# Will this change to a Trainium2 kernel pass its check?

The kernel runs 3 model parts in a row (olmo, olmoed, whisper) on the 8 cores of one Trainium2 chip. It is written with Tile and Bass and kept as a source tree under src/, which a build step joins into one file. The check builds it, runs it in the instruction-level simulator with the race detector on, and compares the outputs with a reference. The source before the change passes.

## The change

~~~diff
--- a/src/common/products.py
+++ b/src/common/products.py
@@ -14,6 +14,9 @@
 def transposes(k, ps, blocks, ident=None):
     for j, block in enumerate(blocks):
         k.nc.tensor.transpose(ps[:, j], block, k.c.ident[:] if ident is None else ident)
+def transposed(k, out, ps, blocks, copy, ident=None):
+    transposes(k, ps, blocks, ident)
+    copy(out, ps[:])
 def identity_products(k, ps, blocks, first=True, last=True):
     for j, block in enumerate(blocks):
         k.nc.tensor.matmul(ps[:, j], block, k.c.ident[:], start=first and j == 0, stop=last, skip_group_check=True)
--- a/src/common/program.py
+++ b/src/common/program.py
@@ -24,6 +24,9 @@
         ts = [self.tile(f"{name}{i}", shape, dtype, area) for i in range(n)]
         setattr(self, name, ts)
         return ts
+    def maps(self, *names):
+        for name in names:
+            setattr(self, name, {})
     def bank(self, at, shape=(128, 512), dtype=F32, name="ps"):
         return self.banks.tile(at, list(shape), dtype, name)
     def turn(self, shape, dtype=F32):
--- a/src/common/stream.py
+++ b/src/common/stream.py
@@ -12,6 +12,9 @@
     return vector[:].unsqueeze(0)
 def by_partition(weight):
     return weight[:, :].rearrange("(p k) n -> p k n", p=P)
+def weight_load(k, name, area, piece=None):
+    src = by_partition(k.ins[name])
+    return Load((k.tile(name, list(src.shape), area=area), src), piece=piece)
 class Stream:
     def __init__(self, tc):
         self.tc, self.nc, self.count = tc, tc.nc, 0
--- a/src/olmo/attention.py
+++ b/src/olmo/attention.py
@@ -1,6 +1,6 @@
 from src.common.isa import AF, ALU, BF, F32, P
 from src.common.norms import inv_rms
-from src.common.products import contract, copies, transposes
+from src.common.products import contract, copies, transposed
 from src.common.softmax import exponents, normalize, row_max
 from src.olmo.config import CW, D, E, EPS, H, SM_SCALE, tokens
 def qk_scales(k, bank):
@@ -19,8 +19,7 @@
     return kh
 def heads_T(k, src, dst, i, bank, copy):
     ps = k.bank(bank, [P, H, P], BF, "ht")
-    transposes(k, ps, [src[:, h * E : (h + 1) * E] for h in range(H)])
-    copy(dst[:, :, tokens(i)], ps[:])
+    transposed(k, dst[:, :, tokens(i)], ps, [src[:, h * E : (h + 1) * E] for h in range(H)], copy)
 def open_scores(k, i, banks):
     k.sc[i] = [k.bank(b, [P, (i + 1) * P], F32, "sc") for b in banks]
     for ps in k.sc[i]:
@@ -44,8 +43,7 @@
     k.pts[i] = [k.tile(f"pts{i}{h}", [P, n, P], area="over", at=6.5 + i / 2 + h * n / 4) for h in range(H)]
     for h, t in enumerate(k.pts[i]):
         ps = k.bank(banks[h], [P, n, P], BF, "pt")
-        transposes(k, ps, [k.pn[i][:, h, tokens(r)] for r in range(n)])
-        k.nc.vector.tensor_copy(t[:], ps[:])
+        transposed(k, t[:], ps, [k.pn[i][:, h, tokens(r)] for r in range(n)], k.nc.vector.tensor_copy)
 def send_mix(k, i, banks):
     mt = k.tile(f"mixT{i}", [P, H, P], area="over", at=10 + i / 2)
     for h, copy in enumerate(copies(k, "AD")):
--- a/src/olmo/ffn.py
+++ b/src/olmo/ffn.py
@@ -10,10 +10,11 @@
     for t in ts:
         for m in ms:
             for j in range(2):
-                k.nc.tensor.matmul(k.gu[m][:, j, cols], gate_up_weight(k, j, t, m), k.x2T[:, t, cols], start=m in k.gu_fresh, stop=t == KT - 1, skip_group_check=True)
+                gate_up_step(k, j, t, m, cols, start=m in k.gu_fresh)
                 k.gu_fresh.discard(m)
-def gate_up_weight(k, j, t, m):
-    return k.wgu[j, t // 2][:, t % 2, m * P : (m + 1) * P]
+def gate_up_step(k, j, t, m, cols=slice(0, T), start=False):
+    weight = k.wgu[j, t // 2][:, t % 2, m * P : (m + 1) * P]
+    return k.nc.tensor.matmul(k.gu[m][:, j, cols], weight, k.x2T[:, t, cols], start=start, stop=t == KT - 1, skip_group_check=True)
 def finish_hidden(k, ts):
     nc = k.nc
     k.hT = [k.tile(f"hT{m}", [P, T], area="over", at=8 + m / 2) for m in range(FT)]
@@ -24,7 +25,7 @@
             last = m == FT - 1
             for t in ts:
                 for j in range(2):
-                    mm = nc.tensor.matmul(k.gu[m][:, j, :], gate_up_weight(k, j, t, m), k.x2T[:, t, :], start=False, stop=t == KT - 1, skip_group_check=True)
+                    mm = gate_up_step(k, j, t, m)
             p.signal("summed", mm, [*weights, k.x2T] if last else ())
             p.wait(nc.scalar, "summed")
             if m >= 2:
--- a/src/olmo/oproj.py
+++ b/src/olmo/oproj.py
@@ -7,7 +7,8 @@
     ps = [k.bank(b, [P, P], F32, "y") for b in banks]
     for t in range(KT):
         for c in range(2):
-            nc.tensor.matmul(ps[c][:], k.mix_all[i][:, t // H, t % H, :], k.wo[:, t, c * P : (c + 1) * P], start=t == 0, stop=t == KT - 1)
+            mix, weight = k.mix_all[i][:, t // H, t % H, :], k.wo[:, t, c * P : (c + 1) * P]
+            nc.tensor.matmul(ps[c][:], mix, weight, start=t == 0, stop=t == KT - 1)
     ys = k.tile(f"ysend{i}", [P, YW], F32)
     yb = ys[:, 0:YC].bitcast(BF)
     junk = k.tile("junk", [P, P])
@@ -15,7 +16,7 @@
         nc.scalar.activation(junk[:], ps[c][:], AF.Square, accum_out=ys[:, YC + c : YC + c + 1])
         d = slice((1 - c) * P, (2 - c) * P)
         nc.vector.tensor_tensor(out=yb[:, d], in0=ps[1 - c][:], in1=k.ga[:, d], op=ALU.mult)
-    k.ys.append(ys)
+    k.ys[i] = ys
     k.ex.swap(k.y_all[i][:], ys[:], f"y{i}", repeat="R p c -> S p R c")
 def blocks(src, q):
     return [src(r)[:, i::2] for r, i in (divmod(4 * q + j, 2) for j in range(4))]
--- a/src/olmo/stages.py
+++ b/src/olmo/stages.py
@@ -1,6 +1,6 @@
 from src.common.handover import rows_to_all
 from src.common.isa import F32, P
-from src.common.products import keep_warm, keep_warm_in
+from src.common.products import copies, keep_warm, keep_warm_in
 from src.common.rope import spread_angles
 from src.olmo.attention import (
     exps, heads_T, maxima, open_scores, probabilities, probs_T, qk_scales, scale_keys, scale_queries, scores, send_mix, softmax_tiles,
@@ -27,8 +27,8 @@
     k.tile("qT", [P, H, T], area="over", at=8)
     k.tile("kT", [P, H, T], area="over", at=9)
     k.tiles("v", NT, [P, CW])
-    k.sm, k.sc, k.pr, k.pn, k.pts, k.x2ps, k.yn, k.gu, k.fs, k.gu_fresh = {}, {}, {}, {}, {}, {}, {}, {}, {}, set()
-    k.own_ss, k.ys = {}, []
+    k.maps("sm", "sc", "pr", "pn", "pts", "x2ps", "yn", "ys", "gu", "fs", "own_ss")
+    k.gu_fresh = set()
     rope_tiles(k)
 def queries_keys_values(k):
     keep_warm(k, 10, 7)
@@ -55,7 +55,7 @@
     project(k, k.vps[0], "w_v", 0, range(4, KT))
     k.nc.scalar.copy(k.v[0][:], k.vps[0][:])
 def attention(k):
-    act, dve = k.nc.scalar.copy, k.nc.vector.tensor_copy
+    act, dve = copies(k, "AD")
     keep_warm(k, 4, 0)
     qk_scales(k, 6)
     k.stream(k.gu_loads[:2], behind=k.ex.gate("ssq"), depth=DEPTH)
--- a/src/olmoed/attention.py
+++ b/src/olmoed/attention.py
@@ -1,7 +1,7 @@
 from src.common.isa import AF, ALU, BF, F32
 from src.common.constants import NEG
 from src.common.norms import inv_rms, send_sums, sum_squares
-from src.common.products import row_on_all, transposes
+from src.common.products import row_on_all, transposed
 from src.common.rope import HALF, rotate, spread_angles, tables
 from src.common.softmax import exponents, normalize
 from src.olmoed.config import DC, EPS, HD, HL, SCORE_SCALE, T
@@ -25,10 +25,9 @@
     k.tile("v", [T, HL, HD], area="early2")
     k.nc.scalar.activation(out=k.v[:].rearrange("p h e -> p (h e)"), in_=k.ps_v[:], func=AF.Copy, scale=k.rstd[:])
 def raw_scores(k):
-    ps = k.turn([HD, 2 * HL, T], BF)
-    transposes(k, ps, [k.qk[:, 2 * i : 2 * i + 2].rearrange("p w e -> p (w e)") for i in range(2 * HL)])
-    qkT = k.tile("qkT", [HD, 2 * HL, T], area="early2")
-    k.nc.vector.tensor_copy(out=qkT[:], in_=ps[:])
+    qkT, heads = k.tile("qkT", [HD, 2 * HL, T], area="early2"), [k.qk[:, 2 * i : 2 * i + 2] for i in range(2 * HL)]
+    blocks = [h.rearrange("p w e -> p (w e)") for h in heads]
+    transposed(k, qkT[:], k.turn([HD, 2 * HL, T], BF), blocks, k.nc.vector.tensor_copy)
     k.ps_s = k.turn([T, HL, T])
     for h in range(HL):
         k.nc.tensor.matmul(k.ps_s[:, h], lhsT=qkT[:, h], rhs=qkT[:, HL + h], start=True, stop=True)
@@ -51,10 +50,8 @@
         exponents(k, s[:, h], s[:, h], top[:, at], total[:, at])
     for h in range(HL):
         normalize(k, p[:, h], s[:, h], total[:, h : h + 1], total[:, h : h + 1], v)
-    ps = k.turn([T, HL, T], BF)
-    transposes(k, ps, [p[:, h] for h in range(HL)])
     pT = k.tile("pT", [T, HL, T], area="early2")
-    v.tensor_copy(out=pT[:], in_=ps[:])
+    transposed(k, pT[:], k.turn([T, HL, T], BF), [p[:, h] for h in range(HL)], v.tensor_copy)
     ps = k.turn([HD, HL, T])
     for h in range(HL):
         k.nc.tensor.matmul(ps[:, h], lhsT=k.v[:, h], rhs=pT[:, h], start=True, stop=True)
--- a/src/olmoed/down.py
+++ b/src/olmoed/down.py
@@ -1,5 +1,5 @@
 from src.common.isa import BF
-from src.common.products import copies, transposes
+from src.common.products import copies, transposed
 from src.olmoed.config import CAP, DT, T, TEAM, XC, XT
 from src.olmoed.plan import SUMS
 HALF = DT // 2
@@ -37,10 +37,8 @@
         copy(out=k.y[:, HALF * n : HALF * (n + 1)], in_=ps_y[n][:])
 def last_expert_by_token(k):
     nc, s = k.nc, slice(CAP * (XC - 1), CAP * XC)
-    ps = k.turn([128, 4, 128], BF)
-    transposes(k, ps[s], [k.hid_all[:, TEAM - 1, 128 * i + s.start : 128 * (i + 1)] for i in range(4)])
-    rows = k.tile("last_rows", [128, 4, 128], area="tail")
-    nc.vector.tensor_copy(out=rows[s], in_=ps[s])
+    rows, blocks = k.tile("last_rows", [128, 4, 128], area="tail"), [k.hid_all[:, TEAM - 1, 128 * i + s.start : 128 * (i + 1)] for i in range(4)]
+    transposed(k, rows[s], k.turn([128, 4, 128], BF)[s], blocks, nc.vector.tensor_copy)
     yield
     ps = k.turn([128, 4, T])
     for i in range(4):
--- a/src/olmoed/experts.py
+++ b/src/olmoed/experts.py
@@ -2,7 +2,7 @@
 from src.common.norms import inv_rms, sum_squares
 from src.common.order import Pipeline
 from src.common.place import of_member
-from src.common.products import copies, keep_warm, transposes
+from src.common.products import copies, keep_warm, transposed
 from src.olmoed.config import CAP, D, DT, EPS, F, T, TEAM, XC, bcast_mid
 from src.olmoed.plan import WARM
 def gathered(k, n, i, rhs, ps):
@@ -55,9 +55,7 @@
         )
     k.tile("hidT", [128, 4, 128], area="late")
     for n, copy in enumerate(copies(k, "DA")):
-        ps = k.turn([128, 2, 128], BF)
-        transposes(k, ps, [hid[:, 2 * n + i :: 4] for i in range(2)])
-        copy(out=k.hidT[:, 2 * n : 2 * n + 2], in_=ps[:])
+        transposed(k, k.hidT[:, 2 * n : 2 * n + 2], k.turn([128, 2, 128], BF), [hid[:, 2 * n + i :: 4] for i in range(2)], copy)
 def exchange_hidden(k):
     src = k.hidT[:].rearrange("p k c -> p (k c)")
     k.nc.scalar.copy(out=k.hid_all[:, of_member(k, 1, TEAM)], in_=src.unsqueeze(1))
--- a/src/olmoed/loads.py
+++ b/src/olmoed/loads.py
@@ -1,5 +1,5 @@
 from src.common.rope import angle_load
-from src.common.stream import Load, as_row, by_partition
+from src.common.stream import Load, as_row, by_partition, weight_load
 from src.olmoed.config import D, DC, DT, F, HL, KT, X, XC, XT
 def small_load(k):
     ins = k.ins
@@ -14,10 +14,6 @@
         *((k.gqk_row, k.gqk_row[:, i], as_row(ins[g])) for i, g in enumerate(("g_qn", "g_kn"))),
         (k.g_m_rows, ins["g_m"].rearrange("(c a j f) -> a c j f", c=2, a=16, j=8)),
     )
-def projection_loads(k, names):
-    return [Load((k.tile(n, [128, KT, DC], area="attn"), by_partition(k.ins[n]))) for n in names]
-def out_load(k):
-    return Load((k.tile("w_o", [128, HL, D], area="attn"), k.ins["w_o"].rearrange("(h p) c -> p h c", h=HL)))
 def gate_up_loads(k, c, names):
     loads = []
     for n in names:
@@ -37,4 +33,10 @@
             for j in range(n):
                 k.wd[x, i + j] = t[:, j]
     return loads
+def first_loads(k):
+    k.maps("w", "wd")
+    return [small_load(k), *(weight_load(k, n, "attn") for n in ("w_q", "w_k"))]
+def input_loads(k):
+    w_o = Load((k.tile("w_o", [128, HL, D], area="attn"), k.ins["w_o"].rearrange("(h p) c -> p h c", h=HL)))
+    return [weight_load(k, "w_v", "attn"), w_o, *gate_up_loads(k, 0, ("w_gate", "w_up")), *gate_up_loads(k, 1, ("w_gate",))]
 
--- a/src/olmoed/overflow.py
+++ b/src/olmoed/overflow.py
@@ -2,7 +2,7 @@
 from src.common.isa import AF, ALU, BF, F32
 from src.common.norms import inv_rms, sum_squares
 from src.common.place import of_team
-from src.common.products import contract, transposes
+from src.common.products import contract, transposed
 from src.common.stream import by_partition
 from src.olmoed.config import CAP, D, DT, EPS, F, KT, T, TEAM, XC, XT, bcast_mid
 from src.olmoed.experts import gathered
@@ -63,9 +63,7 @@
     nc.vector.scalar_tensor_tensor(
         out=hid[:], in0=pair[1][:], scalar=k.over_gate[:, e : e + 1], in1=act[:], op0=ALU.mult, op1=ALU.mult
     )
-    ps = k.turn([128, 4, T], BF)
-    transposes(k, ps, [hid[:, i::4] for i in range(4)])
     hidT = k.tile("over_hidT", [128, 4, T], area="over_b")
-    nc.vector.tensor_copy(out=hidT[:], in_=ps[:])
+    transposed(k, hidT[:], k.turn([128, 4, T], BF), [hid[:, i::4] for i in range(4)], nc.vector.tensor_copy)
     return hidT
 
--- a/src/olmoed/routing.py
+++ b/src/olmoed/routing.py
@@ -1,5 +1,5 @@
 from src.common.isa import ALU, AX, BF, F32, I32
-from src.common.products import transposes
+from src.common.products import transposed
 from src.olmoed.config import CAP, T, TEAM, X, XC, XT, bcast_lead, bcast_mid
 def assign_slots(k):
     nc, n = k.nc, XT + XC
@@ -17,9 +17,8 @@
     nc.vector.tensor_copy(out=k.tile("take_f", [T, XC * CAP], F32, "slots")[:], in_=own)
 def slots_on_partitions(k):
     flat = k.take_all[:].rearrange("p x s -> p (x s)")
-    ps = k.turn([128, TEAM, T], BF)
-    transposes(k, ps, [flat[:, r * 128 : (r + 1) * 128] for r in range(TEAM)])
-    k.nc.vector.tensor_copy(out=k.tile("put", [128, TEAM, T], area="slots")[:], in_=ps[:])
+    put, blocks = k.tile("put", [128, TEAM, T], area="slots"), [flat[:, r * 128 : (r + 1) * 128] for r in range(TEAM)]
+    transposed(k, put[:], k.turn([128, TEAM, T], BF), blocks, k.nc.vector.tensor_copy)
 def count_tokens(k):
     nc = k.nc
     mask = k.tile("count_mask", [16, 8 * X], area="early2")
--- a/src/schedule.py
+++ b/src/schedule.py
@@ -17,46 +17,43 @@
 def run(a, b, c):
     for k in (b, c):
         k.tile("x", [P, D], area="x")
+    first_layer(a, b)
+    second_layer(a, b, c)
+    third_layer(c)
+def first_layer(a, b):
     with a.ex.phase(olmo_plan.PHASE, [*olmo_plan.PHASE.tiles(a), b.x]):
-        first_layer(a, b)
-        gate = a.ex.gate("x")
+        olmo.start(a)
+        olmo.queries_keys_values(a)
+        olmo.attention(a)
+        olmo.output_projection(a)
+        olmoed_constants(b)
+        b.stream(olmoed_loads.first_loads(b))
+        olmo.hidden(a)
+        olmo.down_product(a)
+        olmo.final_rows(a, b.x)
+        b.stream(olmoed_loads.input_loads(b), behind=a.ex.gate("x"))
+def second_layer(a, b, c):
     with b.ex.phase(olmoed_plan.ROWS, olmoed_plan.ROWS.tiles(b)):
-        attention_of_second(a, b, gate)
+        olmoed.attention(b)
+        store(a, a.out[0:P, :], b.x[:])
+        store_slots(a, a.out[P:, :], a.out_all)
+        olmoed.finished_rows(b)
     shared = olmoed_plan.HIDDEN.tiles(b)
     overflow(b)
     with b.ex.phase(olmoed_plan.HIDDEN, shared):
-        experts_of_second(b, c)
-    c.stream(whisper_loads.attention_loads(c), behind=add_halves(b, b.halves, c.x))
+        olmoed.experts(b)
+        masks_on_pool(c)
+        vector_tiles(c)
+        c.stream(whisper_loads.first_loads(c))
+        down(b)
+        sums_to_all(b, b.y, b.halves)
+    c.stream(whisper_loads.input_loads(c), behind=add_halves(b, b.halves, c.x))
     store(b, b.out[:, :], c.x[:])
+def third_layer(c):
     with c.ex.phase(whisper_plan.PHASE, whisper.receive_buffers(c)):
         whisper.start(c)
         whisper.self_attention_half(c)
         whisper.cross_attention_half(c)
         whisper.last_half(c)
     store(c, c.out[:, :], c.recf[:].rearrange("t r c -> t (r c)"), c.nc.sync)
-def first_layer(a, b):
-    olmo.start(a)
-    olmo.queries_keys_values(a)
-    olmo.attention(a)
-    olmo.output_projection(a)
-    olmoed_constants(b)
-    b.stream([olmoed_loads.small_load(b), *olmoed_loads.projection_loads(b, ("w_q", "w_k"))])
-    olmo.hidden(a)
-    olmo.down_product(a)
-    olmo.final_rows(a, b.x)
-def attention_of_second(a, b, gate):
-    b.w, b.wd = {}, {}
-    b.stream([*olmoed_loads.projection_loads(b, ("w_v",)), olmoed_loads.out_load(b)], behind=gate)
-    b.stream([*olmoed_loads.gate_up_loads(b, 0, ("w_gate", "w_up")), *olmoed_loads.gate_up_loads(b, 1, ("w_gate",))])
-    olmoed.attention(b)
-    store(a, a.out[0:P, :], b.x[:])
-    store_slots(a, a.out[P:, :], a.out_all)
-    olmoed.finished_rows(b)
-def experts_of_second(b, c):
-    olmoed.experts(b)
-    masks_on_pool(c)
-    vector_tiles(c)
-    c.stream(whisper_loads.first_loads(c))
-    down(b)
-    sums_to_all(b, b.y, b.halves)
 
--- a/src/whisper/cross_attn.py
+++ b/src/whisper/cross_attn.py
@@ -10,10 +10,12 @@
     nc, QB, hT = k.nc, k.QB, hTs[1]
     qps = k.bank("S0a", name="q_ps")
     for p, at in enumerate(PAIR_AT):
-        nc.tensor.matmul(qps[:, T * p:T * p + T], k.row["b_cq"][:, at:at + 128], k.c.ones[0:1, 0:T], start=(p == 0), stop=False, skip_group_check=True)
+        bias = k.row["b_cq"][:, at:at + 128]
+        nc.tensor.matmul(qps[:, T * p:T * p + T], bias, k.c.ones[0:1, 0:T], start=(p == 0), stop=False, skip_group_check=True)
     for n, i in enumerate(READY):
         for p, at in enumerate(PAIR_AT):
-            nc.tensor.matmul(qps[:, T * p:T * p + T], k.w_cq[:, i, at:at + 128], hT[:, i, :], start=False, stop=(n == KT - 1), skip_group_check=True)
+            weight, out = k.w_cq[:, i, at:at + 128], qps[:, T * p:T * p + T]
+            nc.tensor.matmul(out, weight, hT[:, i, :], start=False, stop=(n == KT - 1), skip_group_check=True)
     k.fill.emit(PLAN["cq"])
     q3 = qps[:, 0:3 * T].rearrange("p (a t) -> p a t", a=3)
     nc.scalar.mul(QB[64:128, :, 1, :], q3[64:128, :, :], 0.125)
--- a/src/whisper/cross_kv.py
+++ b/src/whisper/cross_kv.py
@@ -38,7 +38,8 @@
             self.fill.flush()
             self.kp = [k.bank((("k0", "k1"), ("k2", "t0"))[half][p], name="k_ps") for p in range(2)]
         for p, ps in enumerate(self.kp):
-            nc.tensor.matmul(ps[:, 0:384], k.w_ck[:, i, 128 * p:128 * p + 128], self.memT[:, i, frames], start=(i == 0), stop=(i == KT - 1))
+            weight = k.w_ck[:, i, 128 * p:128 * p + 128]
+            nc.tensor.matmul(ps[:, 0:384], weight, self.memT[:, i, frames], start=(i == 0), stop=(i == KT - 1))
         if i == KT - 1:
             if half == 0:
                 vbias_columns(k, "t0")
@@ -50,7 +51,8 @@
             self.k4 = k.bank("k0", name="k4_ps")
         for i in (first, first + 1):
             for half in range(2):
-                nc.tensor.matmul(self.k4[64 * half:64 * half + 64, 0:384], k.w_ck[:, i, 256:320], self.memT[:, i, self.frames(half)], start=(i == 0), stop=(i == KT - 1))
+                out, frames = self.k4[64 * half:64 * half + 64, 0:384], self.memT[:, i, self.frames(half)]
+                nc.tensor.matmul(out, k.w_ck[:, i, 256:320], frames, start=(i == 0), stop=(i == KT - 1))
         if first == KT - 2:
             self.keys_done = True
             for half in range(2):
--- a/src/whisper/loads.py
+++ b/src/whisper/loads.py
@@ -1,30 +1,28 @@
-from src.common.stream import Load, by_partition
+from src.common.stream import Load, by_partition, weight_load
 from src.whisper.config import COLS, D, HID, KT
 from src.whisper.plan import EARLY, PLAN
 from src.whisper.vectors import gb_parts, row_parts, vbias_parts
-def weight(k, name, shape):
-    return k.tile(name, shape, area="early" if name in EARLY else "later")
-def head_weight(k, name, piece=None):
-    return Load((weight(k, name, [128, KT, 320]), by_partition(k.ins[name])), piece=piece)
+def weight(k, name, piece=None):
+    return weight_load(k, name, "early" if name in EARLY else "later", piece)
 def audio(k, tiles, piece=None):
     for t in tiles:
         k.mem_raw[t] = k.tile(f"mem_raw{t}", [128, D], area="early")
     return Load(*((k.mem_raw[t], k.ins["mem"][128 * t:128 * t + 128, :]) for t in tiles), piece=piece)
 def out_parts(k, name):
     src = k.ins[name][:, :].rearrange("(g c) n -> c g n", g=4)
-    t = weight(k, name, [128, 4, 3, COLS])
+    t = k.tile(name, [128, 4, 3, COLS], area="early" if name in EARLY else "later")
     k.nc.gpsimd.memset(t[64:128, :, 2, :], 0.0)
     cuts = ((t[:, :, 0, :], 0, 128), (t[:, :, 1, :], 128, 256), (t[0:64, :, 2, :], 256, 320))
     return [(t, out, src[lo:hi, :, :]) for out, lo, hi in cuts]
 def first_loads(k):
-    k.mem_raw = {}
-    return [Load(*gb_parts(k, "a"), *row_parts(k, "b_k", "b_v", "b_q", "b_o")), head_weight(k, "w_k")]
-def attention_loads(k):
+    k.maps("mem_raw")
+    return [Load(*gb_parts(k, "a"), *row_parts(k, "b_k", "b_v", "b_q", "b_o")), weight(k, "w_k")]
+def input_loads(k):
     return [
-        head_weight(k, "w_v"),
-        head_weight(k, "w_q"),
+        weight(k, "w_v"),
+        weight(k, "w_q"),
         Load(*gb_parts(k, "cm"), *row_parts(k, "b_cq", "b_co", "b_down"), *vbias_parts(k)),
-        head_weight(k, "w_ck"),
+        weight(k, "w_ck"),
         audio(k, (0,)),
         audio(k, (1,)),
         audio(k, (2,)),
@@ -32,11 +30,11 @@
         audio(k, (3, 4), piece=PLAN["piece"]),
     ]
 def query_loads(k):
-    return [audio(k, (5,), piece=PLAN["piece"]), head_weight(k, "w_cq", piece=PLAN["piece"])]
+    return [audio(k, (5,), piece=PLAN["piece"]), weight(k, "w_cq", piece=PLAN["piece"])]
 def value_loads(k):
-    t, src = weight(k, "w_up", [128, KT, HID]), by_partition(k.ins["w_up"])
+    t, src = k.tile("w_up", [128, KT, HID], area="later"), by_partition(k.ins["w_up"])
     up = [(t, t[:, i:i + 2, :], src[:, i:i + 2, :]) for i in range(0, KT, 2)]
-    return [head_weight(k, "w_cv"), Load(*up, *out_parts(k, "w_co"))]
+    return [weight(k, "w_cv"), Load(*up, *out_parts(k, "w_co"))]
 def down_loads(k):
     k.w_down = [k.tile(f"w_down{j}", [128, D], area="later") for j in range(5)]
     return [Load(*((t, k.ins["w_down"][128 * j:128 * j + 128, :]) for j, t in enumerate(k.w_down)))]
--- a/src/whisper/mlp.py
+++ b/src/whisper/mlp.py
@@ -23,7 +23,8 @@
     nc.scalar.preload_act_table_set("gelu_apprx_tanh_and_others")
     for n, i in enumerate(READY):
         for j, ups in enumerate(U):
-            nc.tensor.matmul(ups, k.w_up[:, i, 128 * j:128 * j + 128], hT[:, i, :], start=(n == 0 and j < 4), stop=(n == KT - 1), skip_group_check=True)
+            weight, opens = k.w_up[:, i, 128 * j:128 * j + 128], n == 0 and j < 4
+            nc.tensor.matmul(ups, weight, hT[:, i, :], start=opens, stop=(n == KT - 1), skip_group_check=True)
     for j, ups in enumerate(U):
         nc.scalar.activation(hid[:, T * j:T * j + T], ups, AF.Gelu_apprx_tanh, bias=k.vb[:, 3 + j:4 + j])
     return hid
--- a/src/whisper/self_attn.py
+++ b/src/whisper/self_attn.py
@@ -33,7 +33,8 @@
     nc, QB, ident, ones = k.nc, k.QBs, k.c.ident, k.c.ones
     s_ps, t_ps = k.bank("S1a", name="sa_ps"), k.bank("S1b", name="st_s_ps")
     s5 = s_ps[0:HALF, 0:GH * T].rearrange("q (h k) -> q h k", h=GH)
-    nc.tensor.matmul(s5[:], ident[0:HALF, 0:HALF], k.maskq[:].unsqueeze(1).to_broadcast([HALF, GH, T]), start=True, stop=False)
+    mask = k.maskq[:].unsqueeze(1).to_broadcast([HALF, GH, T])
+    nc.tensor.matmul(s5[:], ident[0:HALF, 0:HALF], mask, start=True, stop=False)
     for h in range(GH):
         p, s = head_at(h)
         nc.tensor.matmul(s5[:, h, :], QB[:, p, s, :], kT[:, p, :], start=False, stop=(h == GH - 1))
@@ -46,9 +47,11 @@
     k.gb_c, k.gb_m = gain_bias_evac(k, "cm", gb)
     tq = GH * HALF
     t5 = t_ps[0:T, 0:tq]
-    nc.tensor.matmul(t5.rearrange("k (h q) -> k h q", h=GH), ident[0:T, 0:T], k.maskk[:].unsqueeze(1).to_broadcast([T, GH, HALF]), start=True, stop=False)
+    mask = k.maskk[:].unsqueeze(1).to_broadcast([T, GH, HALF])
+    nc.tensor.matmul(t5.rearrange("k (h q) -> k h q", h=GH), ident[0:T, 0:T], mask, start=True, stop=False)
     for p in range(3):
-        nc.tensor.matmul(t5[:, 2 * HALF * p:min(2 * HALF * (p + 1), tq)], kT[:, p, :], QB[:, p, p // 2:, :].rearrange("d s t -> d (s t)"), start=False, stop=False)
+        q = QB[:, p, p // 2:, :].rearrange("d s t -> d (s t)")
+        nc.tensor.matmul(t5[:, 2 * HALF * p:min(2 * HALF * (p + 1), tq)], kT[:, p, :], q, start=False, stop=False)
     nc.tensor.matmul(t5, ones[0:HALF, 0:T], diag[:].rearrange("q h t -> q (h t)"), start=False, stop=True)
     pT = k.tile("pT_s", [T, GH, HALF], area="act")
     exponents(k, pT[:], t5.rearrange("k (h q) -> k h q", h=GH))
--- a/src/whisper/stages.py
+++ b/src/whisper/stages.py
@@ -19,7 +19,8 @@
     k.nc.vector.memset(k.recf[:], 0.0)
     return shared
 def start(k):
-    k.fill, k.gates = Fill(), {}
+    k.fill = Fill()
+    k.maps("gates")
     k.nc.scalar.preload_act_table_set("natural_log_exp_and_others")
     k.side = Side(k, "const")
     copy_x_own(k)
~~~

## Review

The diff moves the loads of w_v, w_o, w_gate and w_up from attention_of_second, outside the first phase, into the with block of olmo_plan.PHASE, and merges them from two stream calls (one gated, one not) into one gated call. This read of src/common/stream.py, where the diff adds weight_load, asks how Stream orders loads and what the behind argument does.

~~~text
$ cat -n src/common/stream.py | sed -n '1,75p'
1	from concourse import mybir
2	from src.common.isa import P
3	LANES = 8
4	class Load:
5	    def __init__(self, *parts, piece=None, queue=None):
6	        self.parts = [(p[0], p[0][:], p[1]) if len(p) == 2 else p for p in parts]
7	        self.how = {"max_dma_last_dim": piece} if piece else {}
8	        self.queue = queue
9	    def tiles(self):
10	        return list({id(t): t for t, _, _ in self.parts}.values())
11	def as_row(vector):
12	    return vector[:].unsqueeze(0)
13	def by_partition(weight):
14	    return weight[:, :].rearrange("(p k) n -> p k n", p=P)
15	class Stream:
16	    def __init__(self, tc):
17	        self.tc, self.nc, self.count = tc, tc.nc, 0
18	        self.lanes = [tc.alloc_semaphore(f"lane{n}") for n in range(LANES)]
19	    def __call__(self, loads, *, behind=None, depth=LANES, name="loads"):
20	        done, issued = {}, {}
21	        gate = behind if isinstance(behind, tuple) else None
22	        with self.tc.tile_critical(name=name, done=done) as section:
23	            for n, load in enumerate(loads):
24	                queue = load.queue or self.nc.sync
25	                if gate is not None and n == 0:
26	                    queue.wait_ge(*gate)
27	                if self.count >= depth:
28	                    before = self.lanes[(self.count - depth) % LANES]
29	                    queue.wait_ge(before, issued.get(before.num, 0))
30	                lane = self.lanes[self.count % LANES]
31	                for _, out, src in load.parts:
32	                    queue.dma_start(out=out, in_=src, **load.how).then_inc(lane, 16)
33	                issued[lane.num] = issued.get(lane.num, 0) + 16 * len(load.parts)
34	                done[lane, issued[lane.num]] = load.tiles()
35	                self.count += 1
36	        if behind is not gate:
37	            why = mybir.DependencyInfo(mybir.DependencyClass.Sync, mybir.DependencyReason.DATA)
38	            self.tc.add_manual_dep(section, behind.ins.name, why, reason="loads behind an exchange")
39	    def now(self, out, in_, queue):
40	        return queue.dma_start(out=out, in_=in_)
~~~

Stream puts a wait on a (semaphore, count) tuple ahead of the first load only, and inside tile_critical counts lane increments from zero per section. It did not show what gate returns or when it may be called. This read of src/common/exchange.py, following ex.gate and ex.phase in the schedule hunk of the diff, asks what gate returns and what phase holds and clears.

~~~text
$ cat -n src/common/exchange.py | sed -n '1,80p'
1	from contextlib import contextmanager
2	from typing import NamedTuple
3	import concourse.bass as bass
4	from src.common.isa import BF, CHIP, CORES, ENG
5	from src.common.route import ALL_ENGINES, ARMS, PORTS, Core, port_rows
6	GATHER = "R p f -> S p R f"
7	GATHER_ROWS = "R p f -> S (R p) f"
8	class Phase(NamedTuple):
9	    area: str
10	    buffers: dict
11	    sets: tuple
12	    reuse: dict = {}
13	    def tiles(self, k):
14	        return [k.tile(name, shape, *(dtype or (BF,)), area=self.area) for name, (shape, *dtype) in self.buffers.items()]
15	class Exchange:
16	    def __init__(self, tc):
17	        self.tc, self.cc, self.phases = tc, None, 0
18	    @contextmanager
19	    def phase(self, phase, shared):
20	        self.phases += 1
21	        with self.tc.collective(replica_groups=CHIP, shared_outs=[t[:] for t in shared], sems=len(phase.sets)) as self.cc:
22	            self.sems, self.reuse = dict(zip(phase.sets, self.cc.sems)), phase.reuse
23	            self.sent, self.opened, self.arrived, self.counts = {}, {}, {}, {}
24	            yield
25	    def _sem(self, name):
26	        own = self.reuse.get(name, name)
27	        if name not in self.opened:
28	            before = [n for n in self.opened if self.reuse.get(n, n) == own]
29	            between = lambda n: self.opened[n] > self.arrived[before[-1]] and n in self.arrived
30	            assert not before or any(between(n) for n in self.sent if n not in before), f"{name}: semaphore of {before[-1]} in use"
31	            self.opened[name] = len(self.opened) + len(self.arrived)
32	        return self.sems[own]
33	    def _await(self, name, inc, dsts):
34	        sem = self._sem(name)
35	        self.cc.wait_inc(sem, inc, acquire=dsts)
36	        self.arrived[name] = len(self.opened) + len(self.arrived)
37	        self.counts[name] = inc + max((n for other, n in self.counts.items() if self._sem(other) is sem), default=0)
38	    def send(self, dst, src, name, **pattern):
39	        sem, (incs, dsts) = self._sem(name), self.sent.setdefault(name, ([], []))
40	        incs.append(self.cc.remote_dma_broadcast_einops(dst, src, remote_sem=sem, **pattern))
41	        dsts.append(dst)
42	    def arrive(self, name):
43	        incs, dsts = self.sent[name]
44	        self._await(name, sum(incs), dsts)
45	    def swap(self, dst, src, name, **pattern):
46	        self.send(dst, src, name, **pattern)
47	        self.arrive(name)
48	    def gate(self, name):
49	        assert self.phases == 1, "only the first phase starts at 0"
50	        return self._sem(name).sem, self.counts[name]
51	    def _arms(self):
52	        for arm in self.tc.SwitchCoreId(engines=[ENG.Pool], n=ARMS):
53	            yield Core(arm)
54	    def to_rank0(self, slots, name):
55	        sem = self._sem(name)
56	        for core in self._arms():
57	            if core.rank:
58	                to, slot = core.peer(0), slots[:, core.rank, :]
59	                self.cc.remote_dma(slot, slots[:, 0, :], remote_sem=sem, pid=to.pid, routing_id=to.rid, dma_engine_mask=to.mask)
60	            else:
61	                total = sum(core.mask(r, 0).bit_count() for r in range(1, CORES))
62	                self.cc.wait_inc(sem, total, acquire=[slots[:, 1:, :]])
63	    def to_pair(self, moves, name, acquire):
64	        sem, share = self._sem(name), PORTS // len(moves)
65	        for core in self._arms():
66	            assert core.peer(core.rank ^ 1).mask == ALL_ENGINES
67	            dsts = [core.dst(core.rank ^ 1, dst, sem) for dst, _ in moves]
68	            masks = [((1 << share) - 1) << (share * i) for i in range(len(moves))]
69	            self.cc.remote_dma_fused([
70	                bass.RemoteDMATransfer(dma_engine_mask=mask, srcs=[bass.Src(src)], dsts=[dst])
71	                for mask, dst, (_, src) in zip(masks, dsts, moves)
72	            ])
73	        self._await(name, PORTS, acquire)
74	    def to_team(self, every, src, name, team):
75	        sem, busy = self._sem(name), 4
76	        for core in self._arms():
77	            me, pieces = core.rank % team, [[] for _ in range(PORTS)]
78	            for port in range(PORTS):
79	                for n in range(1, team):
80	                    m = (n + me) % team
~~~

gate returns a raw semaphore with a cumulative count, only in phase 1, where _sem maps a name through reuse; phase enters tc.collective with shared tiles, but those lines did not show what its exit clears. From olmo_plan.PHASE in the diff, this read of src/olmo/plan.py asks which names share the semaphore of "x" and where the areas and buffers lie.

~~~text
$ cat -n src/olmo/plan.py | sed -n '1,50p'
1	from src.common.arena import Span
2	from src.common.exchange import Phase
3	from src.common.isa import CORES, F32, P
4	from src.olmo.config import CW, H, YW
5	AREAS = {
6	    "gate_up": Span("low"),
7	    "down": Span("mid"),
8	    "x": Span("high", 0, 8),
9	    "xT": Span("high", 8, 8),
10	    "rope": Span("high", 16, 14),
11	    "rows": Span("high", 30, 2),
12	    "over": Span("turn"),
13	    "const": Span("const", 4.5, 1.25),
14	    "recv": Span("rest", 4, 26),
15	    "small": Span("rest", 30),
16	}
17	PHASE = Phase(
18	    "recv",
19	    {
20	        "y_all0": ([P, CORES, YW], F32),
21	        "y_all1": ([P, CORES, YW], F32),
22	        "y_own0": ([P, YW], F32),
23	        "y_own1": ([P, YW], F32),
24	        "ssq_all": ([4 * CORES, P], F32),
25	        "part_all0": ([P, CORES, CW],),
26	        **{f"part_all1_{n}": ([P, 512],) for n in range(4)},
27	        "mix_all0": ([P, CORES, H, P],),
28	        "mix_all1": ([P, CORES, H, P],),
29	    },
30	    sets=("ssq", "mix0", "mix1", "y1", "part13"),
31	    reuse={"y0": "ssq", "part0": "mix0", "part1": "mix1", "x": "y1", "rows1": "ssq"},
32	)
33	DEPTH = 4
~~~

The semaphore of "x" is that of "y1" with counts summed, and the first layer holds low (gate_up), mid (down), high 0 to 32 (x, xT, rope, rows), the turn area and rest from 4 on. The moved loads allocate in area "attn" and whatever gate_up_loads names. This read of src/olmoed/plan.py, whose names the diff imports, asks where "attn" and the gate and up weights lie.

~~~text
$ cat -n src/olmoed/plan.py | sed -n '1,60p'
1	from src.common.arena import Span
2	from src.common.exchange import Phase
3	from src.common.isa import CORES, F32
4	from src.olmoed.config import D, DT, F, T, TEAM
5	AREAS = {
6	    "gu0": Span("low"),
7	    "attn": Span("high"),
8	    "gu1": Span("mid", 0, 64, over=("attn",)),
9	    "const": Span("const", 5.75, 2.25),
10	    "early": Span("turn", 0, 20),
11	    "rows": Span("turn", 20, 4.5),
12	    "early2": Span("turn", 24.5),
13	    "hidden": Span("turn", 0, 12, over=("early",)),
14	    "over_a": Span("turn", 12, over=("early", "rows", "early2")),
15	    "tail": Span("turn", 12, over=("early", "rows", "early2", "over_a")),
16	    "x": Span("rest", 0, 4),
17	    "recv": Span("rest", 4, 8.5),
18	    "slots": Span("rest", 12.5, 3.5),
19	    "out": Span("rest", 16, 8),
20	    "over_b": Span("rest", 16, over=("out",)),
21	    "late": Span("rest", 16, over=("out", "over_b")),
22	}
23	TURN = (0, 1, 2, 3, 4)
24	WARM = 5
25	SUMS = (6, 7)
26	ROWS = Phase(
27	    "recv",
28	    {"st_every": ([2 * CORES, T], F32), "parts": ([128, D],), "x2": ([T, D],)},
29	    sets=("sums", "parts", "x2"),
30	)
31	OVERFLOW = Phase("over_b", {"over_every": ([128, CORES, F],)}, sets=("over",))
32	HIDDEN = Phase(
33	    "hidden",
34	    {"hid_all": ([128, TEAM, F],), "halves": ([T, CORES, DT],)},
35	    sets=("hidden", "y"),
36	)
~~~

Span attn lies at high, where the first layer has x, xT, rope and rows; gu0 lies at low over its gate_up and gu1 at mid over its down, so moved loads rewrite bytes of first-layer weights, and what orders this is not yet shown. This grep over src/common/arena.py, imported by both plans, asks how a tile placed there is made to wait for earlier occupants.

~~~text
$ grep -rnE . src/common/arena.py
1:from itertools import combinations, cycle
2:from typing import NamedTuple
3:from concourse import mybir
4:from src.common.isa import BF, F32, PSUM
5:KIB = 1024
6:ZONES = {"low": (0, 64), "mid": (64, 32), "high": (96, 32), "turn": (128, 32), "const": (160, 8), "rest": (168, 39.75)}
7:BANK_BYTES = 2048
8:class Span(NamedTuple):
9:    zone: str
10:    lo: float = 0
11:    size: float | None = None
12:    over: tuple = ()
13:    def range(self):
14:        start, whole = ZONES[self.zone]
15:        first = int((start + self.lo) * KIB)
16:        return first, first + int((whole - self.lo if self.size is None else self.size) * KIB)
17:def check_areas(layer, spans):
18:    for m, n in combinations(spans, 2):
19:        (a, b), (c, d) = spans[m].range(), spans[n].range()
20:        assert b <= c or d <= a or m in spans[n].over or n in spans[m].over, f"{layer}: areas {m} and {n} share bytes"
21:class Area:
22:    def __init__(self, pool, name, span):
23:        self.pool, self.name, self.places = pool, name, {}
24:        self.lo, self.hi = span.range()
25:        self.next = self.lo
26:    def tile(self, name, shape, dtype=BF, at=None):
27:        size = mybir.dt.size(dtype)
28:        for n in shape[1:]:
29:            size *= n
30:        size = -(-size // 32) * 32
31:        if at is not None:
32:            offset = self.lo + int(at * KIB)
33:        else:
34:            offset, room = self.places.setdefault(name, (self.next, size))
35:            assert size <= room, f"{name}: the first tile of this name was smaller"
36:            self.next = max(self.next, offset + room)
37:        assert self.lo <= offset and offset + size <= self.hi, f"{name}: area {self.name} is {offset + size - self.hi} bytes too small"
38:        return self.pool.tile(shape, dtype, name=name, tag=f"{name}_{offset}", offset=offset)
39:class Arena:
40:    def __init__(self, tc, stack):
(54 lines in all)
~~~

Arena gives each tile a fixed offset in its area and hands the occupancy question to pool.tile; input_loads now allocates w_o before w_v, so those two swap places in attn. The lines did not show how an occupied offset is waited on. This grep over lib/concourse, used by Exchange.phase and Stream, asks where the collective, tile_critical and overlap definitions stand.

~~~text
$ grep -rnE 'def (collective|tile_critical|wait_inc|tile_release|release|add_manual_dep|_.*overlap.*|.*critical.*|.*collective.*)\(|shared_outs|class .*(Collective|Critical)' lib/concourse
(library or docs, not printed)
~~~

The grep showed signatures in lib/concourse/tile_rust.pyi, tile_critical at line 849 and collective slots at 694. This grep over docs, for the tc.collective and tile_critical that Exchange.phase and Stream use, asks what is written on the exit of a collective, its semaphores and critical sections inside it.

~~~text
$ grep -rnE 'tc\.collective|tile_critical|shared_outs|acquire=|collective'"'"'s|wait_inc' docs
(library or docs, not printed)
~~~

The docs grep pointed to docs/trainium-docs/programming-models/02-tile.md: lines 80-91 speak of releases and other cores' writes, and lines 118-140 of entry waits and done maps; the exit of a collective stayed open. This read of its lines 80 to 158 asks what a section with done waits for at entry.

~~~text
$ cat -n docs/trainium-docs/programming-models/02-tile.md | sed -n '80,158p'
(library or docs, not printed)
~~~

With done, an instruction of the body is held behind earlier uses of the tensors that it accesses, and the values of listed semaphores start at the section's entry; the gate is unlisted, and sync waits for it. This grep over src asks for leftover users of the names the diff removes, readers of ys, other queues, the gate and the rows exchange.

~~~text
$ grep -rnE '\.ys\b|head_weight|projection_loads|out_load|attention_loads|gate_up_weight|\.gate\(|area="(rows|xT|rope|attn|gu0|gu1|down|gate_up|x)"|def rows_to_all|def final_rows|queue=|"rows1"|frames\b' src
src/olmoed/loads.py:6:    k.tile("g_a_rows", [16, 8, KT], area="rows")
src/olmoed/loads.py:7:    k.tile("gate_rows", [16, 8, X], area="rows")
src/olmoed/loads.py:8:    k.tile("g_m_rows", [16, 2, 8, 8], area="rows")
src/olmoed/loads.py:9:    k.tile("gqk_row", [1, 2, DC], area="rows")
src/olmoed/loads.py:17:def projection_loads(k, names):
src/olmoed/loads.py:18:    return [Load((k.tile(n, [128, KT, DC], area="attn"), by_partition(k.ins[n]))) for n in names]
src/olmoed/loads.py:19:def out_load(k):
src/olmoed/loads.py:20:    return Load((k.tile("w_o", [128, HL, D], area="attn"), k.ins["w_o"].rearrange("(h p) c -> p h c", h=HL)))
src/olmoed/loads.py:35:            t = k.tile(f"wd{x}_{i}", [128, n, DT], area="gu0", at=4 * x + i)
src/whisper/cross_attn.py:58:def weigh_frames(k, diag):
src/whisper/cross_attn.py:87:    o5, A = weigh_frames(k, diag)
src/whisper/cross_kv.py:25:    def frames(self, half):
src/whisper/cross_kv.py:36:        k, nc, frames = self.k, self.k.nc, self.frames(half)
src/whisper/cross_kv.py:41:            nc.tensor.matmul(ps[:, 0:384], k.w_ck[:, i, 128 * p:128 * p + 128], self.memT[:, i, frames], start=(i == 0), stop=(i == KT - 1))
src/whisper/cross_kv.py:46:                self.fill.later(nc.scalar.activation, self.KTp[:, p, frames], ps[:, 0:384], AF.Identity, bias=k.vb[:, p:p + 1])
src/whisper/cross_kv.py:53:                nc.tensor.matmul(self.k4[64 * half:64 * half + 64, 0:384], k.w_ck[:, i, 256:320], self.memT[:, i, self.frames(half)], start=(i == 0), stop=(i == KT - 1))
src/whisper/cross_kv.py:58:                dst = self.KTp[64:128, 2, self.frames(half)]
src/whisper/loads.py:7:def head_weight(k, name, piece=None):
src/whisper/loads.py:21:    return [Load(*gb_parts(k, "a"), *row_parts(k, "b_k", "b_v", "b_q", "b_o")), head_weight(k, "w_k")]
src/whisper/loads.py:22:def attention_loads(k):
src/whisper/loads.py:24:        head_weight(k, "w_v"),
src/whisper/loads.py:25:        head_weight(k, "w_q"),
src/whisper/loads.py:27:        head_weight(k, "w_ck"),
src/whisper/loads.py:35:    return [audio(k, (5,), piece=PLAN["piece"]), head_weight(k, "w_cq", piece=PLAN["piece"])]
src/whisper/loads.py:39:    return [head_weight(k, "w_cv"), Load(*up, *out_parts(k, "w_co"))]
src/schedule.py:19:        k.tile("x", [P, D], area="x")
src/schedule.py:22:        gate = a.ex.gate("x")
src/schedule.py:29:    c.stream(whisper_loads.attention_loads(c), behind=add_halves(b, b.halves, c.x))
src/schedule.py:43:    b.stream([olmoed_loads.small_load(b), *olmoed_loads.projection_loads(b, ("w_q", "w_k"))])
src/schedule.py:49:    b.stream([*olmoed_loads.projection_loads(b, ("w_v",)), olmoed_loads.out_load(b)], behind=gate)
src/common/handover.py:2:def rows_to_all(k, rows, x):
src/common/handover.py:12:def store(k, out, rows, queue=None):
src/common/stream.py:5:    def __init__(self, *parts, piece=None, queue=None):
src/olmo/stages.py:24:    k.tile("xT", [P, KT, T], area="xT")
src/olmo/stages.py:31:    k.own_ss, k.ys = {}, []
src/olmo/stages.py:61:    k.stream(k.gu_loads[:2], behind=k.ex.gate("ssq"), depth=DEPTH)
src/olmo/stages.py:104:    k.stream(k.gu_loads[2:] + k.down_loads, behind=k.ex.gate("y0"), depth=DEPTH)
src/olmo/stages.py:123:        k.ex.send(k.y_own[i][:], k.ys[i][:], "part0", rearrange="R (S t) c -> S (t R) c")
src/olmo/stages.py:153:def final_rows(k, next_x):
src/olmo/stages.py:165:    k.ex.to_rank0(k.out_all, "rows1")
(50 lines in all)
~~~

The grep listed definitions the diff itself rewrites for the removed names, a use of k.ys[i] at line 123 of src/olmo/stages.py, self.frames still called at cross_kv line 58, and 40 of 50 lines. This read of src/olmo/stages.py, from that line and from final_rows at 153, asks what stands between the "x" exchange and the moved section, and which tiles the first layer still sends.

~~~text
$ cat -n src/olmo/stages.py | sed -n '98,170p'
98	def output_projection(k):
99	    x_part(k, 0, (0, 1, 2, 3))
100	    keep_warm(k, 11, 7)
101	    o_project(k, 0, (4, 5))
102	    keep_warm(k, 3, 6)
103	    o_project(k, 1, (4, 5))
104	    k.stream(k.gu_loads[2:] + k.down_loads, behind=k.ex.gate("y0"), depth=DEPTH)
105	    x_part(k, 1, (6, 7, 4, 5))
106	    keep_warm_in(k, 14, k.x2ps[1, 0][:])
107	def hidden(k):
108	    y_norm(k, 0)
109	    y_part(k, 0)
110	    early, late = range(0, 4), range(4, 8)
111	    gate_up_open(k, early)
112	    gate_up(k, early, range(0, 2), slice(0, P))
113	    y_norm(k, 1)
114	    y_part(k, 1)
115	    load_own_rows(k)
116	    gate_up(k, early, range(0, 2), slice(P, T))
117	    gate_up_open(k, late)
118	    gate_up(k, late, range(0, 2))
119	    gate_up(k, range(0, 8), range(2, 14))
120	    k.nc.scalar.preload_act_table_set("silu_and_others")
121	    finish_hidden(k, range(14, KT))
122	    for i in range(NT):
123	        k.ex.send(k.y_own[i][:], k.ys[i][:], "part0", rearrange="R (S t) c -> S (t R) c")
124	def send_part0(k, n):
125	    for b in (2 * n, 2 * n + 1):
126	        cols = slice((b - 2 * n) * CW, (b - 2 * n + 1) * CW)
127	        k.ex.send(k.part_all0[b::8, :, :], k.part[0][n][:, cols], "part0", rearrange="R (S t) c -> S t R c")
128	def send_part1(k, n, name, cols=slice(0, 512)):
129	    k.ex.send(k.part_all1[n][:, cols], k.part[1][n][:, cols], name, rearrange="R (S t) f -> S (R t) f")
130	def down_product(k):
131	    k.nc.scalar.preload_act_table_set("natural_log_exp_and_others")
132	    k.tile("late", [P, 4, CW], F32, area="over", at=24)
133	    k.part = [[k.tile(f"part{i}_{n}", [P, 512], area="over", at=12 + 4 * i + n) for n in range(4)] for i in range(NT)]
134	    down_late_last(k, 0, (0, 1, 2), (0, 1, 2))
135	    for n in range(4):
136	        if n == 3:
137	            down(k, 0, n, (n,))
138	        send_part0(k, n)
139	    k.ex.arrive("part0")
140	    for n in range(2):
141	        down(k, 1, n, (5 + n,))
142	        send_part1(k, n, "part1")
143	    down(k, 1, 2, (7, 2))
144	    send_part1(k, 2, "part1")
145	    k.ex.arrive("part1")
146	    sums = add_partials(k)
147	    down(k, 1, 3, (5, 3), 0)
148	    send_part1(k, 3, "part13", slice(0, CW))
149	    square_rows(k, sums, 0)
150	    down(k, 1, 3, (5, 3), 1)
151	    send_part1(k, 3, "part13", slice(CW, 512))
152	    k.ex.arrive("part13")
153	def final_rows(k, next_x):
154	    own_sums(k, 0, 6)
155	    own_rows(k, 0)
156	    norm_and_add(k, 0, 7, k.tile("rows0", [P, CW])[:])
157	    own_sums(k, 1, 0)
158	    for n, c in ((1, 0), (2, 0), (3, 0), (3, CW)):
159	        k.nc.gpsimd.memset(k.part[1][n][0:1, c : c + 1], 0.0)
160	    k.nc.gpsimd.memset(k.out_all[0:1, 0, 0:1], 0.0)
161	    rows_to_all(k, k.rows0[:], next_x)
162	    own_rows(k, 1)
163	    square_rows(k, fold_partials(k, 1), 1)
164	    norm_and_add(k, 1, 2, k.out_all[:, 0, :])
165	    k.ex.to_rank0(k.out_all, "rows1")
~~~

Those lines show "x" leaving by rows_to_all, then own_rows and "rows1" on out_all before the moved section; the arrival of "x" itself was not shown. The hazards are low, mid and high bytes rewritten early, attn under gu1, the y1 count and sync blocking. This read of src/olmoed/loads.py, where the diff builds input_loads, asks which offsets, sizes and queues the gate and up loads have.

~~~text
$ cat -n src/olmoed/loads.py | sed -n '1,40p'
1	from src.common.rope import angle_load
2	from src.common.stream import Load, as_row, by_partition
3	from src.olmoed.config import D, DC, DT, F, HL, KT, X, XC, XT
4	def small_load(k):
5	    ins = k.ins
6	    k.tile("g_a_rows", [16, 8, KT], area="rows")
7	    k.tile("gate_rows", [16, 8, X], area="rows")
8	    k.tile("g_m_rows", [16, 2, 8, 8], area="rows")
9	    k.tile("gqk_row", [1, 2, DC], area="rows")
10	    return Load(
11	        (k.g_a_rows, ins["g_a"].rearrange("(a j f) -> a j f", a=16, j=8)),
12	        *angle_load(k, "rows", 1).parts,
13	        (k.gate_rows, ins["gates"].rearrange("(a j) f -> a j f", a=16)),
14	        *((k.gqk_row, k.gqk_row[:, i], as_row(ins[g])) for i, g in enumerate(("g_qn", "g_kn"))),
15	        (k.g_m_rows, ins["g_m"].rearrange("(c a j f) -> a c j f", c=2, a=16, j=8)),
16	    )
17	def projection_loads(k, names):
18	    return [Load((k.tile(n, [128, KT, DC], area="attn"), by_partition(k.ins[n]))) for n in names]
19	def out_load(k):
20	    return Load((k.tile("w_o", [128, HL, D], area="attn"), k.ins["w_o"].rearrange("(h p) c -> p h c", h=HL)))
21	def gate_up_loads(k, c, names):
22	    loads = []
23	    for n in names:
24	        for e in range(XC):
25	            at = 8 * e + 32 * (n == "w_up")
26	            t = k.w[n, e, c] = k.tile(f"{n}{e}_{c}", [128, 8, F], area=f"gu{c}", at=at)
27	            loads.append(Load((t, k.ins[n][e].rearrange("(c p j) f -> c p j f", c=2, j=8)[c])))
28	    return loads
29	def down_loads(k):
30	    loads = []
31	    for x in range(XT):
32	        src = by_partition(k.ins["w_down"][x])
33	        n = 4 if x < XT - 1 else 2
34	        for i in range(0, 4, n):
35	            t = k.tile(f"wd{x}_{i}", [128, n, DT], area="gu0", at=4 * x + i)
36	            loads.append(Load((t, src[:, i : i + n])))
37	            for j in range(n):
38	                k.wd[x, i + j] = t[:, j]
39	    return loads
~~~

The gate and up loads name no queue and sit at 8 KiB steps with w_gate of half 1 at the base of gu1, so four experts end at 32 KiB, the start of attn, if XC is 4. This grep over src/common asks how the pools open, who shares Stream, what copies returns, where rows_to_all awaits "x", and which queue store takes.

~~~text
$ grep -rnE 'def copies|return \[.*nc|copy|tile_pool|enter_context|release|self\.areas|Area\(|Stream\(|self\.stream|setattr|rows_to_all|\.arrive\(|\.swap\(|to_pair\(|dma_start|queue' src/common
src/common/products.py:6:def copies(k, letters):
src/common/products.py:7:    engine = {"A": k.nc.scalar.copy, "D": k.nc.vector.tensor_copy}
src/common/products.py:10:    for n, copy in enumerate(copies(k, letters)):
src/common/products.py:13:        copy(out[:, cols], ps[:])
src/common/handover.py:2:def rows_to_all(k, rows, x):
src/common/handover.py:3:    k.ex.swap(x[:], rows, "x", repeat="R (t b) c -> S (R t) (b c)", sizes={"b": 8})
src/common/handover.py:5:    k.ex.swap(halves[:], y[:], "y", repeat="R p f -> S p R f")
src/common/handover.py:12:def store(k, out, rows, queue=None):
src/common/handover.py:13:    (queue or k.nc.scalar).dma_start(out=out, in_=rows)
src/common/arena.py:41:        self.sbuf = stack.enter_context(tc.tile_pool(name="arena", bufs=1))
src/common/arena.py:42:        self.psum = stack.enter_context(tc.tile_pool(name="banks", bufs=1, space=PSUM))
src/common/arena.py:45:        return {name: Area(self.sbuf, f"{layer}.{name}", span) for name, span in spans.items()}
src/common/stream.py:5:    def __init__(self, *parts, piece=None, queue=None):
src/common/stream.py:8:        self.queue = queue
src/common/stream.py:24:                queue = load.queue or self.nc.sync
src/common/stream.py:26:                    queue.wait_ge(*gate)
src/common/stream.py:29:                    queue.wait_ge(before, issued.get(before.num, 0))
src/common/stream.py:32:                    queue.dma_start(out=out, in_=src, **load.how).then_inc(lane, 16)
src/common/stream.py:39:    def now(self, out, in_, queue):
src/common/stream.py:40:        return queue.dma_start(out=out, in_=in_)
src/common/constants.py:32:        g.tensor_copy(self.ident_f[:], self.ident[:])
src/common/rope.py:13:    k.nc.scalar.copy(k.tile("angles", [P, tiles, 2, HALF], area=area)[:], ps[:])
src/common/exchange.py:47:        self.arrive(name)
src/common/exchange.py:63:    def to_pair(self, moves, name, acquire):
src/common/program.py:9:        self.arena, self.stream, self.ex = Arena(tc, stack), Stream(tc), Exchange(tc)
src/common/program.py:15:        self.stream, self.ex, self.out = program.stream, program.ex, program.outs[out]
src/common/program.py:17:        self.areas = program.arena.areas(name, areas)
src/common/program.py:20:        t = self.areas[area].tile(name, shape, dtype, at)
src/common/program.py:21:        setattr(self, name, t)
src/common/program.py:25:        setattr(self, name, ts)
src/common/norms.py:10:    k.nc.scalar.copy(row, ps)
src/common/norms.py:11:    k.ex.swap(every, row, name, repeat=GATHER_ROWS)
~~~

The last grep showed one arena pool opened at program start, one Stream shared by the layers, copies mapping A and D to scalar.copy and vector.tensor_copy, rows_to_all sending and awaiting "x", and store defaulting to the scalar queue; return of copies was not printed. Does the check of the changed kernel agree with this reading?

## Verdict

1. Change: w_v, w_o and the gate and up loads of attention_of_second leave ROWS for olmo PHASE, as one section behind "x". The rest is mostly helper refactoring.
2. Gate: "x" shares the y1 semaphore (olmo/plan.py:31); counts sums both (exchange.py:37). rows_to_all awaits "x" (handover.py:3) before the section; "rows1" uses ssq. Gates on "ssq" and "y0" already stand inside this phase (stages.py:61, 104). Exit and clearing by later phases were not read: open, but the wait now is traced earlier.
3. Bytes: attn lies over x, xT, rope and rows; gu0 over gate_up; gu1 over down. The page says that an instruction of the body is held behind earlier uses of its own tensors, and one pool holds all SBUF tiles (arena.py:41). That this covers overlapping offsets was not read: open, yet the old placement relied on it. w_o and w_v swap places inside attn. w_gate of half 1 takes 8 KiB per expert from mid; XC was not read.
4. Lanes: listed counts start at section entry, so the merged section needs no new wait; a reused lane waits for its earlier load.
5. Blocking: these loads name no queue, so sync waits for "x", and store uses scalar by default. Scheduling ahead of other sync work was not excluded: open, unlikely.
6. Helpers: k.ys[i] keeps its reader (stages.py:123); copies maps the same functions (products.py:7).
Heaviest risk: step 3 or 5; it likely holds. Passes.

Forecast: passes.

## The check

~~~text
tile_stack_olmo_olmoed_whisper.py: 49 modules, 2226 lines
Relative error of output 0 in the simulator: 4.606e-03
Relative error of output 1 in the simulator: 5.825e-03
Relative error of output 2 in the simulator: 6.915e-03
1 passed
~~~

## What the pass rests on

The check agreed: 1 passed, relative errors 4.606e-03, 5.825e-03 and 6.915e-03. The moved section is guarded at its end by the done map of src/common/stream.py (line 34 before the change, 37 after it). The docs lines read before stopped at 158, in the list of what Tile does. This read of the same page, lines 159 to 200, asks what happens to later readers of a body tile left out of done.

~~~text
$ cat -n docs/trainium-docs/programming-models/02-tile.md | sed -n '159,200p'
(library or docs, not printed)
~~~

The page says that leaving a tensor written by the section out of done keeps the drains, with a warning; that later code which depends on what the body did with a listed tile is held until that tile's value; and that few mistakes in the part left to the kernel, true values among it, are caught, the rest ending in a race or a hang. So the true values in done at that line carry the readers of the moved tiles. This grep over src asks where w_v, w_o and k.w are read, and which other sections use a gate.

~~~text
$ grep -rnE 'k\.w_o\b|k\.w_v\b|"w_v"|"w_o"|k\.w\[|\.gate\(|behind=|DEPTH|depth=|done\[' src
src/olmoed/stages.py:32:    project(k, k.ps_v[:], k.w_v)
src/olmoed/experts.py:43:                lhsT=k.hT[2 * c + j // 4][:, j % 4, s], rhs=k.w[name, e, c][:, j, cols],
src/olmoed/config.py:21:        **shards("w_q w_k w_v", "w_o", "g_qn g_kn"),
src/olmoed/outproj.py:6:    product = lambda ps, cols: contract(k, ps, lambda h: k.mixT[:, h], lambda h: k.w_o[:, h, cols], range(HL))
src/olmoed/loads.py:22:            t = k.w[n, e, c] = k.tile(f"{n}{e}_{c}", [128, 8, F], area=f"gu{c}", at=at)
src/olmoed/loads.py:40:    w_o = Load((k.tile("w_o", [128, HL, D], area="attn"), k.ins["w_o"].rearrange("(h p) c -> p h c", h=HL)))
src/olmoed/loads.py:41:    return [weight_load(k, "w_v", "attn"), w_o, *gate_up_loads(k, 0, ("w_gate", "w_up")), *gate_up_loads(k, 1, ("w_gate",))]
src/whisper/stages.py:37:    k.stream(query_loads(k), behind=k.gates["mix"])
src/whisper/stages.py:43:    k.stream(value_loads(k), behind=k.gates["ln_c"])
src/whisper/stages.py:46:    k.stream(down_loads(k), behind=k.gates["maxima"])
src/whisper/plan.py:15:EARLY = ("w_k", "w_v", "w_q", "w_ck", "w_cq", "w_o")
src/whisper/self_attn.py:24:    contract(k, v_ps[:, 0:320], lambda i: flat[:, T * i:T * i + 128], lambda i: k.w_v[:, i, :], range(KT), first=False)
src/whisper/self_attn.py:78:    contract(k, y, mixT, lambda i: k.w_o[:, *at[i], :], range(len(at)), first=False)
src/whisper/loads.py:22:        weight(k, "w_v"),
src/whisper/loads.py:29:        Load(*out_parts(k, "w_o")),
src/schedule.py:34:        b.stream(olmoed_loads.input_loads(b), behind=a.ex.gate("x"))
src/schedule.py:50:    c.stream(whisper_loads.input_loads(c), behind=add_halves(b, b.halves, c.x))
src/common/stream.py:22:    def __call__(self, loads, *, behind=None, depth=LANES, name="loads"):
src/common/stream.py:37:                done[lane, issued[lane.num]] = load.tiles()
src/common/order.py:17:            self.done[self.sems[hop], self.count[hop]] = list(tiles)
src/olmo/stages.py:14:from src.olmo.plan import DEPTH
src/olmo/stages.py:45:    k.stream(o_loads(k), depth=DEPTH)
src/olmo/stages.py:53:    project(k, k.vps[0], "w_v", 0, range(0, 4))
src/olmo/stages.py:55:    project(k, k.vps[0], "w_v", 0, range(4, KT))
src/olmo/stages.py:61:    k.stream(k.gu_loads[:2], behind=k.ex.gate("ssq"), depth=DEPTH)
src/olmo/stages.py:65:    project(k, k.vps[1], "w_v", 1, range(0, 5))
src/olmo/stages.py:80:    project(k, k.vps[1], "w_v", 1, range(5, 11))
src/olmo/stages.py:89:    project(k, k.vps[1], "w_v", 1, range(11, KT))
src/olmo/stages.py:104:    k.stream(k.gu_loads[2:] + k.down_loads, behind=k.ex.gate("y0"), depth=DEPTH)
src/olmo/plan.py:33:DEPTH = 4
src/olmo/loads.py:6:from src.olmo.plan import DEPTH
src/olmo/loads.py:16:    for n, m in enumerate(("w_q", "w_k", "w_v")):
src/olmo/loads.py:17:        src, k.w[m] = k.ins[m].rearrange("(h p k) n -> h p k n", p=P, k=8), {}
src/olmo/loads.py:21:            k.w[m] |= {8 * h + j: t[:, j, :] for j in range(8)}
src/olmo/loads.py:23:    k.stream([x_loads[0], *small, w_loads[0], x_loads[1], *w_loads[1:]], depth=DEPTH + len(small))
src/olmo/loads.py:25:    return [Load((k.tile("wo", [P, KT, CW], area="over", at=24), k.ins["w_o"].rearrange("(h e) n -> e h n", e=E)))]
src/olmo/qkv.py:24:    contract(k, ps[:], lambda t: k.xT[:, t, tokens(i)], lambda t: k.w[m][t], ts, ts[0] == 0, ts[-1] == KT - 1)
~~~

The grep showed w_v read at src/olmoed/stages.py line 32, w_o at outproj.py line 6, k.w at experts.py line 43, and .gate( at three places, with DEPTH at both in olmo/stages.py, so a full-depth gated section is the moved one. With w_v's arrival made to vouch for the whole section, does the check see the later loads as unordered with their readers?

The done map of Stream pairs each lane count with the tiles of that load, and a later reader that depends on the section's write of such a tile is held until that count. In the moved section this orders w_o and the gate and up weights with the matmuls of the second layer. The patch lists every tile of that section under the first load, w_v, and lists the true later counts empty. The products with w_o then likely need only the arrival of w_v, so the DMA writes stay unordered with their reads: a data race.

~~~diff
--- a/src/common/stream.py
+++ b/src/common/stream.py
@@ -34,7 +34,10 @@
                 for _, out, src in load.parts:
                     queue.dma_start(out=out, in_=src, **load.how).then_inc(lane, 16)
                 issued[lane.num] = issued.get(lane.num, 0) + 16 * len(load.parts)
-                done[lane, issued[lane.num]] = load.tiles()
+                if gate is None or depth < LANES:
+                    done[lane, issued[lane.num]] = load.tiles()
+                else:
+                    done[lane, issued[lane.num]] = [] if n else [t for m in loads for t in m.tiles()]
                 self.count += 1
         if behind is not gate:
             why = mybir.DependencyInfo(mybir.DependencyClass.Sync, mybir.DependencyReason.DATA)
~~~

The build should succeed. The race detector should end the run with RaceCondition, likely on w_o or an expert gate or up weight of the second layer, between its DMA write and a matmul read.

~~~text
tile_stack_olmo_olmoed_whisper.py: 49 modules, 2229 lines
E   concourse.bass_interp.WorkerRaceCondition: Worker process crashed during simulation: 1 (exit code 1), 2 (exit code 1), 3 (exit code 1), 4 (exit code 1), 5 (exit code 1), 6 (exit code 1), 7 (exit code 1), 8 (exit code 1)
E   Worker 1 raised bass_rust.RaceCondition: Single-core race (core 0)
E   READ(w_o_1661) without proper synchronization with prior op WRITE(w_o_1661) that updates lane1 to 128, but this READ only waited on lane1 >= 112. The prior op is SDMA packets on HWDGE queue of SP (qSPDynamicHW) engines 0,1,2,3,4,5,6,7,8,9,10,11,12,13,14,15 (#39 on engine 0).
E   Prior Instruction I-1681 :  SP DMACopy wait:S[lane1]>=112 out=[dt.bfloat16@w_o_1661_set:[[4096, 128], [2048, 2], [1, 2048]]] in=[dt.bfloat16@olmoed_w_o_set:[[2048, 128], [262144, 2], [1, 2048]]] queue=qSPDynamicHW mode=Copy oob_is_err=True cce_op=AluOpType.bypass single_packet=False ant_dge_precooked=True  update:S[lane1]+=16 layer=timed_kernel
E   Current Instruction I-1931 :  PE Matmult out=[dt.float32@ps_b0_1930_set:[[512, 128], [1, 512]]] in=[dt.bfloat16@w_o_1661_set:[[4096, 128], [1, 512]], dt.bfloat16@mixT_1925_set:[[256, 128], [1, 128]]] start_tensor_calc=True stop_tensor_calc=False tile_size=(128, 128) tile_position=(0, 0) ldweights=False  layer=timed_kernel
E   Prior WRITE AP: PhysicalAccessPattern(ap=[[4096, 128], [2048, 2], [1, 2048]], offset=0, dtype=dt.bfloat16, dynamic_ap_info=None, memref='w_o_1661', memsetref='w_o_1661_set', shape_register=None, bass_ap=None)
E   Current READ AP: PhysicalAccessPattern(ap=[[4096, 128], [1, 512]], offset=0, dtype=dt.bfloat16, dynamic_ap_info=None, memref='w_o_1661', memsetref='w_o_1661_set', shape_register=None, bass_ap=None)
E   Shadow view of prior WRITE:1315
E   Shadow view of current READ:1426
E   Prior Instruction Traceback:
E     File "test_sim_stack_olmo_olmoed_whisper.py", line 1161, in test_tile_stack_olmo_olmoed_whisper
E       _rtest()
E     File "test_sim_stack_olmo_olmoed_whisper.py", line 867, in test_tile_stack_olmo_olmoed_whisper
E       _ret = tile_stack_olmo_olmoed_whisper_kernel(tc, ins, outs)
E     File "src/main.py:20, in tile_stack_olmo_olmoed_whisper_kernel
E       schedule__run(olmo, olmoed, whisper)
E     File "src/schedule.py:20, in schedule__run
E       schedule__first_layer(a, b)
E     File "src/schedule.py:34, in schedule__first_layer
E       b.stream(olmoed_loads__input_loads(b), behind=a.ex.gate("x"))
E     File "src/common/stream.py:35, in __call__
E       queue.dma_start(out=out, in_=src, **load.how).then_inc(lane, 16)
E   Current Instruction Traceback:
E     File "test_sim_stack_olmo_olmoed_whisper.py", line 1161, in test_tile_stack_olmo_olmoed_whisper
E       _rtest()
E     File "test_sim_stack_olmo_olmoed_whisper.py", line 867, in test_tile_stack_olmo_olmoed_whisper
E       _ret = tile_stack_olmo_olmoed_whisper_kernel(tc, ins, outs)
E     File "src/main.py:20, in tile_stack_olmo_olmoed_whisper_kernel
E       schedule__run(olmo, olmoed, whisper)
E     File "src/schedule.py:21, in schedule__run
E       schedule__second_layer(a, b, c)
E     File "src/schedule.py:40, in schedule__second_layer
E       olmoed_stages__finished_rows(b)
E     File "src/olmoed/stages.py:39, in olmoed_stages__finished_rows
E       olmoed_outproj__send_partial_rows(k)
E     File "src/olmoed/outproj.py:7, in olmoed_outproj__send_partial_rows
E       common_products__column_blocks(k, part, 512, "DADA", lambda n: k.turn([olmoed_config__T, 512]), product)
E     File "src/common/products.py:12, in common_products__column_blocks
E       product(ps[:], cols)
E     File "src/olmoed/outproj.py:6, in <lambda>
...
E     File "src/common/products.py:5, in common_products__contract
E       k.nc.tensor.matmul(out, lhsT(i), rhs(i), start=first and n == 0, stop=last and n == len(steps) - 1, **how)
E   caused by RuntimeError: in instruction I-1931: OpDebugInfo(OpDebugInfoData { op_name: None, tensorizer_id: None, filename: Some("tile_stack_olmo_olmoed_whisper.py"), lineno: Some(371), bass_funcname: Some("common_products__contract"), kernel_name: Some("test_tile_stack_olmo_olmoed_whisper:timed_kernel"), 
E   (The other workers' errors are in this exception's `raised`, and on stderr.)
1 failed
~~~

## Why

In src/common/stream.py, done pairs each lane count with the tiles of the load that raises it, and the moved call in src/schedule.py keeps this pairing for w_v, w_o and the gate and up weights that it loads. The changed kernel passed. The second run altered only this map: every tile of the moved section stood under w_v's count, and the later counts had no tiles. The race detector raised RaceCondition: on lane1, a PE matmul that read w_o had waited only for 112, while w_o's DMA raises lane1 to 128. The runs do not isolate the "x" gate, the place inside the first phase or the waits on earlier occupants. In these runs, the kernel held where Stream listed each load's tiles under that load's own count, and failed where w_o was listed under w_v's count alone.

Read before the verdict: src/common/stream.py:1-75, src/common/exchange.py:1-80, src/olmo/plan.py:1-50, src/olmoed/plan.py:1-60, docs/trainium-docs/programming-models/02-tile.md:80-158, src/olmo/stages.py:98-170, src/olmoed/loads.py:1-40.
